# Will this change to a Trainium2 kernel pass its check?

The kernel runs 3 model parts in a row (electra, cnx2, lstm) on the 8 cores of one Trainium2 chip. It is written with Tile and Bass and kept as a source tree under src/, which a build step joins into one file. The check builds it, runs it in the instruction-level simulator with the race detector on, and compares the outputs with a reference. The source before the change passes.

## The change

~~~diff
--- a/src/common/arena.py
+++ b/src/common/arena.py
@@ -21,6 +21,8 @@
             start += nbytes(shape, dtype)
         assert start <= TOTAL, (plan[-1][0], start)
         return start
+    def share(self, name, shape, dtype):
+        self.at[name] = self.nc.dram_tensor(name, list(shape), dtype, addr_space="Shared")
     def __getitem__(self, name):
         return self.at[name]
     def pair_of(self, ap):
--- a/src/common/exchange.py
+++ b/src/common/exchange.py
@@ -10,11 +10,11 @@
         self.sent = Line(env.tc, f"{self.name}_out{len(self.outs) or ''}", env.nc.gpsimd.remote_dma_broadcast_local_sem_inc)
         self.outs.append(self.sent)
         env.transfers.append(self.sent)
-    def send(self, env, dst, src, kind, pattern, **sizes):
+    def send(self, env, dst, src, kind, pattern, shared=False, **sizes):
         if self.renew and self.sent.n:
             self.own(env)
         env.nc.gpsimd.remote_dma_broadcast_einops(dst, src, self.arrived.sem, self.sent.sem, sizes=sizes or None, **{kind: pattern})
-        self.arrived.n += ARRIVED
+        self.arrived.n += ARRIVED * (2 if shared else 1)
         self.sent.n += self.sent.step
         return self.arrived.n
     def close(self, s, dst, src):
--- a/src/common/map.py
+++ b/src/common/map.py
@@ -14,6 +14,7 @@
     work = max(a.stack(bridge, electra.FRONT), a.stack(bridge, electra.BACK), a.stack(state, cnx2.WORK))
     cweights = a.stack(work, cnx2.WEIGHTS)
     assert a.stack(work, lstm.POST) <= cweights
-    end = a.stack(cweights, lstm.RECUR + lstm.STORED)
-    assert end <= TOTAL
+    assert a.stack(cweights, lstm.RECUR) <= TOTAL
+    for t in electra.SHARED + lstm.SHARED:
+        a.share(*t)
 
--- a/src/electra/leave.py
+++ b/src/electra/leave.py
@@ -34,7 +34,7 @@
         i, self.i = self.i, self.i + 1
         a, cols = self.env.arena, slice(128 * i, 128 * i + 128)
         s.need(self.env.nc.gpsimd, "e_y0")
-        self.mail.send(self.env, a["e_y0all"][:, :, cols], a["e_y0"][:, cols], "repeat", "R p f -> S p R f")
+        self.mail.send(self.env, a["e_y0all"][:, :, cols], a["e_y0"][:, cols], "repeat", "R p f -> S p R f", shared=True)
         if i == 3:
             self.mail.close(s, ["e_y0all"], ["e_y0"])
 def store(env):
--- a/src/electra/plan.py
+++ b/src/electra/plan.py
@@ -22,5 +22,6 @@
     ("e_nT", (128, 4, KEEP), BF16), ("e_hid", (128, 16, KEEP), BF16),
 ]
 ROWS = [("e_rows", (1, 6, D), BF16)]
-KEPT = [("e_y0", (KEEP, D), BF16), ("e_y0all", (KEEP, HEADS, D), BF16)]
+KEPT = [("e_y0", (KEEP, D), BF16)]
+SHARED = [("e_y0all", (KEEP, HEADS, D), BF16)]
 
--- a/src/lstm/last.py
+++ b/src/lstm/last.py
@@ -2,12 +2,11 @@
 from concourse.alu_op_type import AluOpType as Op
 from src.common.exchange import Mail
 from src.common.pe import linger, transpose
-from src.lstm.config import SLOTS, UNITS
-from src.lstm.post import HALF, Post
+from src.lstm.config import SLOTS
+from src.lstm.post import Post
 Act = mybir.ActivationFunctionType
-BLOCK = 64
 class Last(Post):
-    banks = {"project": (0, 0), "flip": (0, 1), "up": (0, 0), "turn": ((1, 1), (0, 1), (1, 1)), "down": ((3, 0), (2, 0), (2, 1)), "total": ((3, 1), (0, 0))}
+    banks = {"project": (0, 0), "flip": (0, 1), "up": (0, 0), "turn": ((1, 1), (0, 1), (1, 0)), "down": ((3, 0), (2, 0), (2, 1)), "total": (0, 0)}
     root = "act"
     def __init__(self, *args):
         super().__init__(*args)
@@ -36,6 +35,11 @@
         if end == SLOTS:
             self.note("up", (s.pe, s.pe(mm)))
             s.done(s.pe, s.pe.n, "l_X", "l_wmup")
+    def scale(self):
+        super().scale()
+        a, s, r = self.a, self.s, self.r
+        m = s.dve(self.nc.vector.tensor_scalar_mul(a["l_diag"][0:r, 0:r], a["ident"][0:r, 0:r], a["l_mv"][0:r, self.ring, 2:3]))
+        self.note("diag", (s.dve, m))
     def finish(self):
         a, nc, s, r, i = self.a, self.nc, self.s, self.r, self.ring
         ps, mv = a.banks[self.banks["up"][0]][0:r, self.banks["up"][1], :], a["l_mv"][0:r, i, :]
@@ -43,38 +47,38 @@
         self.need(nc.vector, "up", "scale")
         self.before("turned", nc.vector, 2)
         self.before("hid_read", nc.scalar, 2)
+        self.before("hid_read", nc.vector, 2)
         for e in (nc.scalar, nc.vector):
             self.before("p_sent", e, 2)
-        s.need(nc.vector, "l_sums")
-        z = []
-        for c in cols:
-            zf = s.dve(nc.vector.scalar_tensor_tensor(out=a["l_zf"][0:r, c], in0=a["l_sums"][0:r, c], scalar=mv[:, 0:1], in1=ps[:, c], op0=Op.mult, op1=Op.add))
-            s.dve.hold(nc.vector, zf)
-            z.append(s.dve(nc.vector.tensor_scalar_mul(a["l_z"][0:r, i, c], a["l_zf"][0:r, c], mv[:, 2:3])))
-        s.give(self.banks["up"], s.dve, zf)
-        hid = [self.hidden(m, cols[m], z[m]) for m in range(2)]
+        s.need(nc.vector, "l_sums", "l_bmup")
+        s.need(nc.scalar, "l_bmup")
+        z = [s.dve(nc.vector.scalar_tensor_tensor(out=a["l_z"][0:r, i, c], in0=a["l_sums"][0:r, c], scalar=mv[:, 0:1], in1=ps[:, c], op0=Op.mult, op1=Op.add)) for c in cols]
+        s.give(self.banks["up"], s.dve, z[2])
+        self.need(nc.tensor, "diag")
+        hid = [self.hidden(m, cols[m], z[m]) for m in range(3)]
         self.env.stream.hold(nc.tensor, "l_wmdown")
         banks = [s.take(bank)[0:r, :] for bank in self.banks["down"]]
         for m in range(3):
-            if m == 1:
-                hid.append(self.hidden(2, cols[2], z[2]))
-            s.act.hold(nc.tensor, hid[m])
-            w = a["l_wmdown"][:, m, :].rearrange("p (s n f) -> p n s f", s=8, n=3)
+            hid[m][0].hold(nc.tensor, hid[m][1])
             for n in range(3):
-                mm = nc.tensor.matmul(banks[n].rearrange("p (s f) -> p s f", s=8), lhsT=a["l_hid"][:, i, m, 0:r], rhs=w[:, n], start=m == 0, stop=m == 2)
+                mm = nc.tensor.matmul(banks[n], lhsT=a["l_hid"][:, i, m, 0:r], rhs=a["l_wmdown"][:, m, 512 * n:512 * n + 512], start=m == 0, stop=m == 2)
                 if m == 2:
                     self.leave(n, banks[n], s.pe(mm))
-        s.done(s.pe, s.pe.n, "l_hid", "l_wmdown", "l_z", "ident")
+        s.done(s.pe, s.pe.n, "l_hid", "l_wmdown", "l_z", "l_diag")
         s.done(s.act, s.act.n, "l_hid", "l_bmup", "l_psend")
-        s.done(s.dve, s.dve.n, "l_z", "l_zf", "l_mv", "l_sums", "l_psend")
+        s.done(s.dve, s.dve.n, "l_z", "l_mv", "l_sums", "l_psend", "l_diag", "l_hid")
     def hidden(self, m, cols, z):
         a, nc, s, r, bank = self.a, self.nc, self.s, self.r, self.banks["turn"][m]
-        ps = s.take(bank)[:, 0:r]
+        ps, out, b = s.take(bank)[:, 0:r], a["l_hid"][:, self.ring, m, 0:r], a["l_bmup"][:, m:m + 1]
         s.dve.hold(nc.tensor, z)
-        s.pe.hold(nc.scalar, s.pe(transpose(self.env, ps, a["l_z"][0:r, self.ring, cols], a["ident"][0:r, 0:r])))
-        s.need(nc.scalar, "l_bmup")
-        h = s.act(nc.scalar.activation(a["l_hid"][:, self.ring, m, 0:r], ps, Act.Relu, bias=a["l_bmup"][:, m:m + 1]))
-        s.give(bank, s.act, h)
+        mark = s.pe(transpose(self.env, ps, a["l_z"][0:r, self.ring, cols], a["l_diag"][0:r, 0:r]))
+        if m == 1:
+            s.pe.hold(nc.vector, mark)
+            h = (s.dve, s.dve(nc.vector.tensor_scalar(out=out, in0=ps, scalar1=b, scalar2=0.0, op0=Op.add, op1=Op.max)))
+        else:
+            s.pe.hold(nc.scalar, mark)
+            h = (s.act, s.act(nc.scalar.activation(out, ps, Act.Relu, bias=b)))
+        s.give(bank, *h)
         return h
     def leave(self, n, ps, mark):
         a, nc, s, r = self.a, self.nc, self.s, self.r
@@ -86,25 +90,5 @@
             s.pe.hold(nc.vector, mark)
             line, m = s.dve, s.dve(nc.vector.tensor_copy(out=out, in_=ps))
         s.give(self.banks["down"][n], line, m)
-        line.hold(nc.gpsimd, m)
-        dst = a["l_precv"][0:r, self.g, :, BLOCK * n:BLOCK * n + BLOCK]
-        self.note("precv", (self.p_mail.arrived, self.p_mail.send(self.env, dst, out, "rearrange", "R p (S f) -> S p R f")))
-    def total(self):
-        a, nc, s, g, r = self.a, self.nc, self.s, self.g, self.r
-        linger(self.env, s, (1, 0), (self.p_mail.sent, self.p_mail.sent.n), 1)
-        self.need(nc.tensor, "precv")
-        self.before("o_sent", nc.vector, 2)
-        for h, bank in enumerate(self.banks["total"]):
-            c = slice(HALF * h, HALF * h + HALF)
-            ps = s.take(bank)[0:r, 0:HALF]
-            self.bias(ps, "l_bmd", c)
-            for k in range(8):
-                mm = nc.tensor.matmul(ps, lhsT=a["ident"][0:r, 0:r], rhs=a["l_precv"][0:r, g, k, c], start=False, stop=k == 7)
-            s.pe.hold(nc.vector, s.pe(mm))
-            m = s.dve(nc.vector.tensor_tensor(out=a["l_own"][0:r, self.ring, c], in0=ps, in1=a["l_xo"][0:r, g, c], op=Op.add))
-            s.dve.hold(nc.gpsimd, m)
-            arrived = self.o_mail.send(self.env, a[f"l_out{g}"][0:r, :, c], a["l_own"][0:r, self.ring, c], "repeat", "R p f -> S p R f")
-        s.done(self.o_mail.arrived, arrived, f"l_out{g}")
-        s.done(s.pe, s.pe.n, "l_precv", "ident", "l_bmd", "ones")
-        s.done(s.dve, s.dve.n, "l_own", "l_xo")
+        self.note(f"part{n}_", (line, m))
 
--- a/src/lstm/layer.py
+++ b/src/lstm/layer.py
@@ -11,11 +11,11 @@
 Act = mybir.ActivationFunctionType
 FILL = {
     0: "rows 0, spin 6", 1: "rows 1, spin 6", 2: "rows 2, columns, spin 6", 3: "spin 8", 4: "0.project, spin 2, 0.flip", 5: "bias, gain 0 12, spin 4",
-    6: "sums 0 12", 7: "0.up 0 12", 8: "0.turn, spin 1, 1.project", 9: "1.flip, 0.down 0 1", 10: "0.down 2, spin 4", 11: "1.up 0 6, 2.project 0, spin 4",
+    6: "sums 0 12", 7: "0.up 0 12", 8: "0.turn, spin 1, 1.project", 9: "1.flip, 0.down 0 1", 10: "0.down 2, spin 4", 11: "1.up 0 6, 2.project 0, spin 3",
 }
 LEE = {1: "y0", 2: "y0", 3: "y0", 4: "y0", 5: "0.share_x", 10: "1.share_x", 11: "0.share_parts"}
-TAIL = """2.project 1, 1.up 6 9, 2.flip, 2.share_x, sqrt, 1.up 9 12, 0.total, 0.share_out, spin 2, 1.turn, 1.down 0, 2.up 0 6, 1.down 1, 2.up 6 12,
-    1.down 2, 1.share_parts, 2.finish, 1.total, 1.share_out, 2.total"""
+TAIL = """2.project 1, 1.up 6 9, 2.flip, 2.share_x, sqrt, 1.up 9 12, 0.total, spin 2, 1.turn, 1.down 0 1, 2.up 0 6, 1.down 2, 1.share_parts,
+    0.share_out, 2.up 6 12, 2.finish, 2.share_parts, 1.total, 1.share_out, 2.total, 2.share_out"""
 RESIDUAL = {1: 0, 2: 1, 7: 2}
 STORES = {6: "e_y0all", 7: "l_y1r"}
 class Stages:
--- a/src/lstm/plan.py
+++ b/src/lstm/plan.py
@@ -19,7 +19,7 @@
     ("l_xres", (128, 2, UNITS), F32), ("l_xo", (128, 3, UNITS), F32),
     ("l_st", (128, 2, 6), F32), ("l_stall", (128, 2, 8, 6), F32), ("l_mv", (128, 2, 8), F32),
     ("l_psend", (128, 2, H), BF16), ("l_precv", (128, 3, 8, UNITS), BF16),
-    ("l_own", (128, 2, UNITS), BF16),
+    ("l_own", (128, 2, UNITS), BF16), ("l_diag", (128, 128), BF16),
 ]
-STORED = [(f"l_out{g}", (128, 8, UNITS), BF16) for g in range(3)]
+SHARED = [(f"l_out{g}", (128, 8, UNITS), BF16) for g in range(3)]
 
--- a/src/lstm/post.py
+++ b/src/lstm/post.py
@@ -204,7 +204,7 @@
     def share_out(self):
         r = self.r
         self.need(self.nc.gpsimd, "own")
-        m = self.o_mail.send(self.env, self.a[f"l_out{self.g}"][0:r, :, :], self.a["l_own"][0:r, self.ring, :], "repeat", "R p f -> S p R f")
+        m = self.o_mail.send(self.env, self.a[f"l_out{self.g}"][0:r, :, :], self.a["l_own"][0:r, self.ring, :], "repeat", "R p f -> S p R f", shared=True)
         self.s.done(self.o_mail.arrived, m, f"l_out{self.g}")
         self.note("o_sent", (self.o_mail.sent, self.o_mail.sent.n))
         self.s.done(self.o_mail.sent, self.o_mail.sent.n, "l_own")
~~~

## Review

The diff deletes Last.total in src/lstm/last.py, so Last uses the total of its Post base class, whose share_out the diff also edits. What do the stages of Post in src/lstm/post.py wait for?

~~~text
$ cat -n src/lstm/post.py | sed -n '1,80p'
1	from concourse import bass, mybir
2	from concourse.alu_op_type import AluOpType as Op
3	from src.common import norm
4	from src.common.pe import transpose
5	from src.lstm.config import BATCH, EPS, MID, SLOTS, UNITS, weight_slot
6	Act = mybir.ActivationFunctionType
7	HALF = UNITS // 2
8	RINGS = {"project": (3, 1), "flip": (2, 0), "up": (3, 0), "turn": (2, 1), "down": ((3, 0), (2, 0), (2, 1)), "total": (3, 1)}
9	class Post:
10	    banks, root = RINGS, "pool"
11	    def __init__(self, env, s, g, steps, x_mail, p_mail, o_mail):
12	        self.env, self.s, self.g, self.a, self.nc, self.steps = env, s, g, env.arena, env.nc, steps
13	        self.r, self.ring = BATCH * len(steps), g % 2
14	        self.x_mail, self.p_mail, self.o_mail = x_mail, p_mail, o_mail
15	    def note(self, key, *marks):
16	        self.s.note(f"{key}{self.g}", *marks)
17	    def need(self, engine, *keys):
18	        self.s.need(engine, *(f"{key}{self.g}" for key in keys))
19	    def before(self, key, engine, n=1):
20	        if self.g >= n:
21	            self.s.need(engine, f"{key}{self.g - n}")
22	    def residual(self):
23	        a, g, r, row = self.a, self.g, self.r, BATCH * self.steps[0]
24	        rows = slice(row % 128, row % 128 + r)
25	        src = a["l_y1r"][rows, row // 128, bass.ds(self.env.pid["pool"] % 4 * UNITS, UNITS)]
26	        self.s.need(self.nc.gpsimd, f"l_y1r{row // 128}")
27	        self.before("xo_made", self.nc.gpsimd, 2)
28	        if rows.start:
29	            self.s.pool.hold(self.nc.gpsimd, self.s.pool.n)
30	        self.note("xres", (self.s.pool, self.s.pool(self.nc.gpsimd.tensor_copy(out=a["l_xres"][0:r, self.ring, :], in_=src))))
31	        if rows.start:
32	            self.s.pool.hold(self.nc.gpsimd, self.s.pool.n)
33	        self.s.done(self.s.pool, self.s.pool.n, "l_xres")
34	    def bias(self, ps, name, cols=slice(0, UNITS)):
35	        a = self.a
36	        self.env.stream.hold(self.nc.tensor, name)
37	        self.nc.tensor.matmul(ps, lhsT=a["ones"][0:1, 0:ps.shape[0]], rhs=a[name][:, cols], start=True, stop=False)
38	    def keep(self, step):
39	        a, s, k = self.a, self.s, BATCH * self.steps.index(step)
40	        if k == 0:
41	            self.before("kept_read", self.nc.vector)
42	        m = s.dve(self.nc.vector.tensor_copy(out=a["l_tr"][:, :, k:k + BATCH], in_=a["l_hT"][:, step + 1, :].rearrange("p (c b) -> p c b", b=BATCH)))
43	        self.note("kept", (s.dve, m))
44	        s.done(s.dve, m, "l_tr", "l_hT")
45	    def project(self, part=None):
46	        a, nc, s, g, r = self.a, self.nc, self.s, self.g, self.r
47	        bank, xo = self.banks["project"], a["l_xo"][0:r, g, :]
48	        ps = (a.banks[bank[0]][:, bank[1], :] if part else s.take(bank))[:, 0:UNITS]
49	        if part:
50	            out, h = ps[r - BATCH:r, :], lambda c: a["l_hT"][:, self.steps[-1] + 1, BATCH * c:BATCH * c + BATCH]
51	        else:
52	            n = r if part is None else r - BATCH
53	            out, h = ps[0:n, :], lambda c: a["l_tr"][:, c, 0:n]
54	            self.need(nc.tensor, "kept")
55	        self.env.stream.hold(nc.tensor, "l_wo")
56	        self.bias(out, "l_bo")
57	        for c in range(SLOTS):
58	            mm = nc.tensor.matmul(out, lhsT=h(c), rhs=a["l_wo"][:, weight_slot(c), :], start=False, stop=c == SLOTS - 1)
59	        m = s.pe(mm)
60	        self.note("kept_read", (s.pe, m))
61	        if part == 0:
62	            return
63	        s.pe.hold(nc.vector, m)
64	        self.need(nc.vector, "xres")
65	        self.before("flipped", nc.vector, 2)
66	        self.before("x_sent", nc.vector, 2)
67	        x = [s.dve(nc.vector.tensor_tensor(out=out, in0=ps[0:r, :], in1=a["l_xres"][0:r, self.ring, :], op=Op.add)) for out in (a["l_xs"][0:r, self.ring, :], xo)]
68	        s.give(bank, s.dve, x[1])
69	        self.note("xs", (s.dve, x[0]))
70	        self.note("xo_made", (s.dve, x[1]))
71	        s.dve.hold(nc.vector, x[1])
72	        st = s.dve(nc.vector.bn_stats(out=a["l_st"][0:r, self.ring, :], in_=xo))
73	        self.note("st", (s.dve, st))
74	        s.done(s.pe, m, "l_hT", "l_tr", "l_wo", "l_bo", "ones")
75	        s.done(s.dve, st, "l_xres", "l_xo", "l_st", "l_xs")
76	    def flip(self):
77	        a, nc, s, r = self.a, self.nc, self.s, self.r
78	        ps, xs = s.take(self.banks["flip"]), a["l_xs"][0:r, self.ring, :]
79	        self.need(nc.tensor, "xs")
80	        for h in range(2):
~~~

The same hunk of src/lstm/post.py ends at line 210. What do the later stages, from line 81, take, need, note and release?

~~~text
$ cat -n src/lstm/post.py | sed -n '81,160p'
81	            mm = transpose(self.env, ps[0:HALF, r * h:r * h + r], xs[:, HALF * h:HALF * h + HALF], a["ident"][0:r, 0:r])
82	        m = s.pe(mm)
83	        self.note("flipped", (s.pe, m))
84	        s.pe.hold(nc.scalar, m)
85	        self.before("x_sent", nc.scalar, 2)
86	        out = a["l_xT"][:, self.ring, :, :].rearrange("p h r -> p (h r)")[:, 0:2 * r]
87	        c = s.act(nc.scalar.activation(out, ps[0:HALF, 0:2 * r], Act.Copy))
88	        s.give(self.banks["flip"], s.act, c)
89	        self.note("xT", (s.act, c))
90	        s.done(s.pe, m, "l_xs", "ident")
91	        s.done(s.act, c, "l_xT")
92	    def X(self):
93	        return self.a["l_X"][:, self.ring, :, :].rearrange("p s r -> p (s r)")[:, 0:SLOTS * self.r].rearrange("p (s r) -> p s r", s=SLOTS)
94	    def share_x(self):
95	        a, env, nc, mail, r, i = self.a, self.env, self.nc, self.x_mail, self.r, self.ring
96	        self.need(nc.gpsimd, "st")
97	        self.need(nc.gpsimd, "xT")
98	        mail.send(env, a["l_stall"][0:r, i, :, :], a["l_st"][0:r, i, :], "repeat", "R p f -> S p R f")
99	        x, xT = self.X(), a["l_xT"][:, i, :, :].rearrange("p h r -> p (h r)")
100	        for h in range(2):
101	            m = mail.send(env, x[:, 6 * h:6 * h + 6, :], xT[:, r * h:r * h + r], "repeat", "R (k q) f -> S (q R) k f", k=6, q=16)
102	        self.note("x", (mail.arrived, m))
103	        self.note("x_sent", (mail.sent, mail.sent.n))
104	        if self.g:
105	            mail.close(self.s, ["l_X", "l_stall"], ["l_xT", "l_st"])
106	    def scale(self):
107	        a, nc, s, r, i = self.a, self.nc, self.s, self.r, self.ring
108	        self.need(nc.vector, "x")
109	        m = norm.row_scale(self.env, s, a["l_stall"][0:r, i, :, :].rearrange("p r f -> p (r f)"), 8, a["l_mv"][0:r, i, :], EPS, root=self.root)
110	        self.note("scale", (s.dve if self.root == "act" else s.pool, m))
111	        s.done(s.dve, s.dve.n, "l_stall", "l_mv")
112	        s.done(s.pool, s.pool.n, "l_mv", "half")
113	        s.done(s.act, s.act.n, "l_mv")
114	    def up(self, first, end):
115	        a, nc, s, r, i, bank, ks = self.a, self.nc, self.s, self.r, self.ring, self.banks["up"], range(first, end)
116	        if first == 0:
117	            self.scale()
118	        ps = (s.take(bank) if ks[0] == 0 else a.banks[bank[0]][:, bank[1], :])[0:r, 0:MID]
119	        self.need(nc.tensor, "x")
120	        s.need(nc.tensor, "l_wmup")
121	        x = self.X()
122	        for k in ks:
123	            mm = nc.tensor.matmul(ps, lhsT=x[:, k, :], rhs=a["l_wmup"][:, k, :], start=k == 0, stop=k == SLOTS - 1)
124	        if ks[-1] != SLOTS - 1:
125	            return
126	        m = s.pe(mm)
127	        s.pe.hold(nc.vector, m)
128	        self.need(nc.vector, "scale")
129	        s.need(nc.vector, "l_sums")
130	        self.before("turned", nc.vector, 2)
131	        z, mv = a["l_zf"][0:r, :], a["l_mv"][0:r, i, :]
132	        m2 = s.dve(nc.vector.scalar_tensor_tensor(out=z, in0=a["l_sums"][0:r, :], scalar=mv[:, 0:1], in1=ps, op0=Op.mult, op1=Op.add))
133	        s.give(self.banks["up"], s.dve, m2)
134	        s.dve.hold(nc.vector, m2)
135	        z = s.dve(nc.vector.tensor_scalar_mul(a["l_z"][0:r, i, :], z, mv[:, 2:3]))
136	        self.note("z", (s.dve, z))
137	        s.done(s.pe, m, "l_X", "l_wmup")
138	        s.done(s.dve, z, "l_z", "l_zf", "l_mv", "l_sums")
139	    def turn(self):
140	        a, nc, s, r, i = self.a, self.nc, self.s, self.r, self.ring
141	        ps = s.take(self.banks["turn"])[:, 0:3 * r].rearrange("p (m r) -> p m r", m=3)
142	        self.need(nc.tensor, "z")
143	        for m in range(3):
144	            mm = transpose(self.env, ps[:, m, :], a["l_z"][0:r, i, 128 * m:128 * m + 128], a["ident"][0:r, 0:r])
145	        mark = s.pe(mm)
146	        self.note("turned", (s.pe, mark))
147	        s.pe.hold(nc.scalar, mark)
148	        s.need(nc.scalar, "l_bmup")
149	        self.before("hid_read", nc.scalar, 2)
150	        for m in range(3):
151	            h = s.act(nc.scalar.activation(a["l_hid"][:, i, m, 0:r], ps[:, m, :], Act.Relu, bias=a["l_bmup"][:, m:m + 1]))
152	            self.note(f"hid{m}_", (s.act, h))
153	        s.give(self.banks["turn"], s.act, h)
154	        s.done(s.pe, mark, "l_z", "ident")
155	        s.done(s.act, h, "l_hid", "l_bmup")
156	    def down(self, *ns):
157	        a, nc, s, r, i = self.a, self.nc, self.s, self.r, self.ring
158	        self.env.stream.hold(nc.tensor, "l_wmdown")
159	        for e in (nc.scalar, nc.vector):
160	            self.before("p_sent", e, 2)
~~~

The diff edits share_out at line 204 of src/lstm/post.py. What do the stages just before it wait for and send?

~~~text
$ cat -n src/lstm/post.py | sed -n '161,225p'
161	        for n in ns:
162	            bank = self.banks["down"][n]
163	            ps = s.take(bank)[0:r, :]
164	            for m in range(3):
165	                self.need(nc.tensor, f"hid{m}_")
166	                mm = nc.tensor.matmul(ps, lhsT=a["l_hid"][:, i, m, 0:r], rhs=a["l_wmdown"][:, m, 512 * n:512 * n + 512], start=m == 0, stop=m == 2)
167	            m = s.pe(mm)
168	            out = a["l_psend"][0:r, i, 512 * n:512 * n + 512]
169	            if n:
170	                s.pe.hold(nc.scalar, m)
171	                mark = (s.act, s.act(nc.scalar.activation(out, ps, Act.Copy)))
172	            else:
173	                s.pe.hold(nc.vector, m)
174	                mark = (s.dve, s.dve(nc.vector.tensor_copy(out=out, in_=ps)))
175	            self.note(f"part{n}_", mark)
176	            s.give(bank, *mark)
177	        self.note("hid_read", (s.pe, m))
178	        s.done(s.pe, s.pe.n, "l_hid", "l_wmdown")
179	        s.done(s.act, s.act.n, "l_psend")
180	        s.done(s.dve, s.dve.n, "l_psend")
181	    def share_parts(self):
182	        r = self.r
183	        for n in range(3):
184	            self.need(self.nc.gpsimd, f"part{n}_")
185	        m = self.p_mail.send(self.env, self.a["l_precv"][0:r, self.g, :, :], self.a["l_psend"][0:r, self.ring, :], "rearrange", "R p (S f) -> S p R f")
186	        self.note("precv", (self.p_mail.arrived, m))
187	        self.s.done(self.p_mail.arrived, m, "l_precv")
188	        self.note("p_sent", (self.p_mail.sent, self.p_mail.sent.n))
189	        self.s.done(self.p_mail.sent, self.p_mail.sent.n, "l_psend")
190	    def total(self):
191	        a, nc, s, g, r = self.a, self.nc, self.s, self.g, self.r
192	        ps = s.take(self.banks["total"])[0:r, 0:UNITS]
193	        self.bias(ps, "l_bmd")
194	        self.need(nc.tensor, "precv")
195	        for k in range(8):
196	            mm = nc.tensor.matmul(ps, lhsT=a["ident"][0:r, 0:r], rhs=a["l_precv"][0:r, g, k, :], start=False, stop=k == 7)
197	        m = s.pe(mm)
198	        s.pe.hold(nc.vector, m)
199	        self.before("o_sent", nc.vector, 2)
200	        self.note("own", (s.dve, s.dve(nc.vector.tensor_tensor(out=a["l_own"][0:r, self.ring, :], in0=ps, in1=a["l_xo"][0:r, g, :], op=Op.add))))
201	        s.give(self.banks["total"], s.dve, s.dve.n)
202	        s.done(s.pe, m, "l_precv", "ident", "l_bmd", "ones")
203	        s.done(s.dve, s.dve.n, "l_own", "l_xo")
204	    def share_out(self):
205	        r = self.r
206	        self.need(self.nc.gpsimd, "own")
207	        m = self.o_mail.send(self.env, self.a[f"l_out{self.g}"][0:r, :, :], self.a["l_own"][0:r, self.ring, :], "repeat", "R p f -> S p R f")
208	        self.s.done(self.o_mail.arrived, m, f"l_out{self.g}")
209	        self.note("o_sent", (self.o_mail.sent, self.o_mail.sent.n))
210	        self.s.done(self.o_mail.sent, self.o_mail.sent.n, "l_own")
211	    def store(self):
212	        row = BATCH * self.steps[0]
213	        self.nc.sync.dma_start(out=self.env.outs[2][row:row + self.r, :], in_=self.a[f"l_out{self.g}"][0:self.r, :, :].rearrange("p r f -> p (r f)"))
~~~

The diff changes several parts of src/lstm/last.py. What does the file before the change hold around the hunks: share_x and up?

~~~text
$ cat -n src/lstm/last.py | sed -n '1,80p'
1	from concourse import mybir
2	from concourse.alu_op_type import AluOpType as Op
3	from src.common.exchange import Mail
4	from src.common.pe import linger, transpose
5	from src.lstm.config import SLOTS, UNITS
6	from src.lstm.post import HALF, Post
7	Act = mybir.ActivationFunctionType
8	BLOCK = 64
9	class Last(Post):
10	    banks = {"project": (0, 0), "flip": (0, 1), "up": (0, 0), "turn": ((1, 1), (0, 1), (1, 1)), "down": ((3, 0), (2, 0), (2, 1)), "total": ((3, 1), (0, 0))}
11	    root = "act"
12	    def __init__(self, *args):
13	        super().__init__(*args)
14	        self.second = Mail(self.env, "l_x2")
15	    def share_x(self):
16	        a, env, r, i = self.a, self.env, self.r, self.ring
17	        x, xT = self.X(), a["l_xT"][:, i, :, :].rearrange("p h r -> p (h r)")
18	        half = lambda mail, h: mail.send(env, x[:, 6 * h:6 * h + 6, :], xT[:, r * h:r * h + r], "repeat", "R (k q) f -> S (q R) k f", k=6, q=16)
19	        self.need(self.nc.gpsimd, "xT", "st")
20	        half(self.x_mail, 0)
21	        m = self.x_mail.send(env, a["l_stall"][0:r, i, :, :], a["l_st"][0:r, i, :], "repeat", "R p f -> S p R f")
22	        self.note("x", (self.x_mail.arrived, m))
23	        self.note("x_sent", (self.x_mail.sent, self.x_mail.sent.n))
24	        self.note("xb", (self.second.arrived, half(self.second, 1)))
25	    def up(self, first, end):
26	        a, nc, s, bank, x = self.a, self.nc, self.s, self.banks["up"], self.X()
27	        if first == 0:
28	            self.scale()
29	            linger(self.env, s, (1, 0), s.board[f"x_sent{self.g}"][0], 2)
30	        else:
31	            self.need(nc.tensor, "xb")
32	        self.need(nc.tensor, "x")
33	        ps = (s.take(bank) if first == 0 else a.banks[bank[0]][:, bank[1], :])[0:self.r, 0:384]
34	        for k in range(first, end):
35	            mm = nc.tensor.matmul(ps, lhsT=x[:, k, :], rhs=a["l_wmup"][:, k, :], start=k == 0, stop=k == SLOTS - 1)
36	        if end == SLOTS:
37	            self.note("up", (s.pe, s.pe(mm)))
38	            s.done(s.pe, s.pe.n, "l_X", "l_wmup")
39	    def finish(self):
40	        a, nc, s, r, i = self.a, self.nc, self.s, self.r, self.ring
41	        ps, mv = a.banks[self.banks["up"][0]][0:r, self.banks["up"][1], :], a["l_mv"][0:r, i, :]
42	        cols = [slice(128 * m, 128 * m + 128) for m in range(3)]
43	        self.need(nc.vector, "up", "scale")
44	        self.before("turned", nc.vector, 2)
45	        self.before("hid_read", nc.scalar, 2)
46	        for e in (nc.scalar, nc.vector):
47	            self.before("p_sent", e, 2)
48	        s.need(nc.vector, "l_sums")
49	        z = []
50	        for c in cols:
51	            zf = s.dve(nc.vector.scalar_tensor_tensor(out=a["l_zf"][0:r, c], in0=a["l_sums"][0:r, c], scalar=mv[:, 0:1], in1=ps[:, c], op0=Op.mult, op1=Op.add))
52	            s.dve.hold(nc.vector, zf)
53	            z.append(s.dve(nc.vector.tensor_scalar_mul(a["l_z"][0:r, i, c], a["l_zf"][0:r, c], mv[:, 2:3])))
54	        s.give(self.banks["up"], s.dve, zf)
55	        hid = [self.hidden(m, cols[m], z[m]) for m in range(2)]
56	        self.env.stream.hold(nc.tensor, "l_wmdown")
57	        banks = [s.take(bank)[0:r, :] for bank in self.banks["down"]]
58	        for m in range(3):
59	            if m == 1:
60	                hid.append(self.hidden(2, cols[2], z[2]))
61	            s.act.hold(nc.tensor, hid[m])
62	            w = a["l_wmdown"][:, m, :].rearrange("p (s n f) -> p n s f", s=8, n=3)
63	            for n in range(3):
64	                mm = nc.tensor.matmul(banks[n].rearrange("p (s f) -> p s f", s=8), lhsT=a["l_hid"][:, i, m, 0:r], rhs=w[:, n], start=m == 0, stop=m == 2)
65	                if m == 2:
66	                    self.leave(n, banks[n], s.pe(mm))
67	        s.done(s.pe, s.pe.n, "l_hid", "l_wmdown", "l_z", "ident")
68	        s.done(s.act, s.act.n, "l_hid", "l_bmup", "l_psend")
69	        s.done(s.dve, s.dve.n, "l_z", "l_zf", "l_mv", "l_sums", "l_psend")
70	    def hidden(self, m, cols, z):
71	        a, nc, s, r, bank = self.a, self.nc, self.s, self.r, self.banks["turn"][m]
72	        ps = s.take(bank)[:, 0:r]
73	        s.dve.hold(nc.tensor, z)
74	        s.pe.hold(nc.scalar, s.pe(transpose(self.env, ps, a["l_z"][0:r, self.ring, cols], a["ident"][0:r, 0:r])))
75	        s.need(nc.scalar, "l_bmup")
76	        h = s.act(nc.scalar.activation(a["l_hid"][:, self.ring, m, 0:r], ps, Act.Relu, bias=a["l_bmup"][:, m:m + 1]))
77	        s.give(bank, s.act, h)
78	        return h
79	    def leave(self, n, ps, mark):
80	        a, nc, s, r = self.a, self.nc, self.s, self.r
~~~

Those lines showed the marks of Post: scale at line 109 takes its mark from norm.row_scale, and finish in src/lstm/last.py held for it at line 43. The new scale override reads l_mv column 2 on nc.vector with no hold of that mark. Which engine writes column 2 last in row_scale, and does anything there wait for it?

~~~text
$ cat -n src/common/norm.py | sed -n '1,50p'
1	from concourse import mybir
2	from concourse.alu_op_type import AluOpType as Op
3	Act = mybir.ActivationFunctionType
4	STAT = 6
5	def row_chunk_stats(env, s, stats, i, x):
6	    return s.dve(env.nc.vector.bn_stats(out=stats[:, STAT * i:STAT * i + STAT], in_=x))
7	def row_scale(env, s, stats, chunks, mv, eps, root="act"):
8	    nc, dve = env.nc, s.dve
9	    dve.hold(nc.vector, dve.n)
10	    m = dve(nc.vector.bn_aggr(out=mv[:, 0:2], in_=stats[:, 0:STAT * chunks]))
11	    if root == "act":
12	        dve.hold(nc.scalar, m)
13	        s.need(nc.scalar, "eps5")
14	        m = s.act(nc.scalar.activation(mv[:, 1:2], mv[:, 1:2], Act.Sqrt, bias=env.eps(eps, mv.shape[0])))
15	        s.act.hold(nc.vector, m)
16	        return dve(nc.vector.reciprocal(mv[:, 2:3], mv[:, 1:2]))
17	    dve.hold(nc.vector, m)
18	    m = dve(nc.vector.tensor_scalar(out=mv[:, 1:2], in0=mv[:, 1:2], scalar1=eps, scalar2=None, op0=Op.add))
19	    dve.hold(nc.gpsimd, m)
20	    s.need(nc.gpsimd, "half")
21	    return s.pool(nc.gpsimd.tensor_tensor(out=mv[:, 2:3], in0=mv[:, 1:2], in1=env.arena["half"][0:mv.shape[0], 0:1], op=Op.pow))
22	def row_normal(env, s, out, x, mv):
23	    return s.dve(env.nc.vector.tensor_scalar(out=out, in0=x, scalar1=mv[:, 0:1], scalar2=mv[:, 2:3], op0=Op.subtract, op1=Op.mult))
~~~

The reads of src/lstm/post.py and src/lstm/last.py showed that transpose comes from src/common/pe.py, and the diff now hands it l_diag in place of ident. Does transpose multiply by its last operand, and what does linger do with a mark?

~~~text
$ cat -n src/common/pe.py | sed -n '1,50p'
1	def spin(env, s, bank, n):
2	    a, ps = env.arena, s.take(bank)
3	    for _ in range(n):
4	        for j in range(4):
5	            env.nc.tensor.matmul(ps[32 * j:32 * j + 32, :], lhsT=a["ones"][:, 0:32], rhs=a["zeros"][:], start=True, stop=True)
6	def linger(env, s, bank, sent, n):
7	    sent[0].hold(env.nc.tensor, sent[1])
8	    spin(env, s, bank, n)
9	def transpose(env, out, src, ident):
10	    return env.nc.tensor.matmul(out, lhsT=src, rhs=ident, start=True, stop=True)
~~~

The earlier reads did not show the stage order, which the diff changes in src/lstm/layer.py through TAIL. In which order do the stages of groups 0, 1 and 2 issue, and which groups are Last?

~~~text
$ cat -n src/lstm/layer.py | sed -n '1,80p'
1	from concourse import mybir
2	from src.common import tables
3	from src.common.exchange import Mail
4	from src.common.pe import linger, spin
5	from src.electra import leave
6	from src.lstm import prepare, rows
7	from src.lstm.config import STEPS, TILES
8	from src.lstm.last import Last
9	from src.lstm.post import Post
10	from src.lstm.recur import Recurrence
11	Act = mybir.ActivationFunctionType
12	FILL = {
13	    0: "rows 0, spin 6", 1: "rows 1, spin 6", 2: "rows 2, columns, spin 6", 3: "spin 8", 4: "0.project, spin 2, 0.flip", 5: "bias, gain 0 12, spin 4",
14	    6: "sums 0 12", 7: "0.up 0 12", 8: "0.turn, spin 1, 1.project", 9: "1.flip, 0.down 0 1", 10: "0.down 2, spin 4", 11: "1.up 0 6, 2.project 0, spin 4",
15	}
16	LEE = {1: "y0", 2: "y0", 3: "y0", 4: "y0", 5: "0.share_x", 10: "1.share_x", 11: "0.share_parts"}
17	TAIL = """2.project 1, 1.up 6 9, 2.flip, 2.share_x, sqrt, 1.up 9 12, 0.total, 0.share_out, spin 2, 1.turn, 1.down 0, 2.up 0 6, 1.down 1, 2.up 6 12,
18	    1.down 2, 1.share_parts, 2.finish, 1.total, 1.share_out, 2.total"""
19	RESIDUAL = {1: 0, 2: 1, 7: 2}
20	STORES = {6: "e_y0all", 7: "l_y1r"}
21	class Stages:
22	    def __init__(self, env, s, posts, y0):
23	        self.env, self.s, self.posts, self.share = env, s, posts, y0
24	    def __call__(self, names):
25	        for name, *args in (n.split() for n in names.split(",") if n.strip()):
26	            tile, _, what = name.rpartition(".")
27	            getattr(self.posts[int(tile)] if tile else self, what)(*map(int, args))
28	    def spin(self, n):
29	        spin(self.env, self.s, (1, 0), n)
30	    def rows(self, t):
31	        rows.turn(self.env, self.s, t)
32	    def columns(self):
33	        prepare.mlp_columns(self.env, self.s)
34	    def bias(self):
35	        prepare.mlp_bias(self.env, self.s)
36	    def gain(self, a, b):
37	        prepare.mlp_gain(self.env, self.s, range(a, b))
38	    def sums(self, a, b):
39	        prepare.mlp_sums(self.env, self.s, range(a, b), (2, 1))
40	    def sqrt(self):
41	        tables.warm(self.env, self.s, Act.Sqrt)
42	    def y0(self):
43	        self.share.quarter(self.s)
44	def run(env, s, loads):
45	    mails = {n: Mail(env, f"l_{n}") for n in ("x0", "x1", "p0", "p1", "p2", "o0", "o1", "o2")}
46	    posts = [(Last if g == 2 else Post)(env, s, g, steps, mails[f"x{g % 2}"], mails[f"p{g}"], mails[f"o{g}"]) for g, steps in enumerate(TILES)]
47	    rec, y0 = Recurrence(env, s), leave.Share(env)
48	    stages = Stages(env, s, posts, y0)
49	    tables.warm(env, s, Act.Sigmoid)
50	    rows.gather(env, s)
51	    for i in range(STEPS):
52	        step(env, s, rec, posts, i, stages)
53	        env.stream.issue(s, loads[i] if i < len(loads) else [], gate=(s.dve, rec.copied))
54	        if i in STORES:
55	            s.done(s.dve, rec.copied, STORES[i])
56	    rec.close()
57	    rec.mails[(STEPS - 1) % 2].arrived.hold(env.nc.tensor, rec.arrived[STEPS])
58	    stages(TAIL)
59	    s.settle(env.nc.scalar, *(p.o_mail.arrived for p in posts), y0.mail.arrived)
60	    return posts
61	def step(env, s, rec, posts, i, stages):
62	    nc = env.nc
63	    if i == 0:
64	        env.stream.hold(nc.tensor, "l_bin", "l_wback")
65	        s.need(nc.tensor, "l_start", "l_win")
66	        rec.bias(0)
67	        rec.gates_h(0, stop=False)
68	        s.need(nc.tensor, "y1t_first0")
69	        rec.gates_x(0, range(0, 3))
70	        s.need(nc.tensor, "y1t_first1")
71	        rec.ready = s.pe(rec.gates_x(0, range(3, 6), stop=True))
72	        s.need(nc.tensor, "y1t")
73	    else:
74	        rec.gates_h(i)
75	        for e in (nc.vector, nc.gpsimd):
76	            rec.mails[(i - 1) % 2].arrived.hold(e, rec.arrived[i])
77	        next(p for p in posts if i - 1 in p.steps).keep(i - 1)
78	        stages(LEE.get(i, ""))
79	    rec.cell(i)
80	    if i + 1 < STEPS:
~~~

The diff moves e_y0all and the l_out tiles into shared DRAM and adds share in src/common/arena.py. Which lines over the whole of src/ name these tiles, the lists that place them, the arrival count, or hold, need and done?

~~~text
$ grep -rnE 'e_y0all|l_out|STORED|SHARED|KEPT|ARRIVED|\.at\b|def (hold|need|done|give|take|note|own|close|share|stack|pair_of|rest|send)|l_diag|"ident"|barrier' src
src/electra/rows.py:54:        nc.tensor.matmul(bank[half], lhsT=a["ident"][0:KEEP, 0:KEEP], rhs=a["e_res"][:, cols], start=True, stop=False)
src/electra/rows.py:63:    s.done(pe, pe.n, "e_mixR", "e_wo", "e_res", "e_rows", "ident")
src/electra/plan.py:25:KEPT = [("e_y0", (KEEP, D), BF16), ("e_y0all", (KEEP, HEADS, D), BF16)]
src/electra/leave.py:8:    nc, a, ident, col, pe, act, dve, xb = env.nc, env.arena, env.arena["ident"], env.arena["col_a"], s.pe, s.act, s.dve, env.arena["c_xb"]
src/electra/leave.py:37:        self.mail.send(self.env, a["e_y0all"][:, :, cols], a["e_y0"][:, cols], "repeat", "R p f -> S p R f")
src/electra/leave.py:39:            self.mail.close(s, ["e_y0all"], ["e_y0"])
src/electra/leave.py:42:    al = a["e_y0all"]
src/electra/ffn.py:12:    nc, a, ident, col, pe, act, dve = env.nc, env.arena, env.arena["ident"], env.arena["col_a"], s.pe, s.act, s.dve
src/electra/attend.py:11:    nc, a, ident, mix = env.nc, env.arena, env.arena["ident"], env.arena["e_mixT"]
src/electra/qkv.py:8:    nc, a, ident = env.nc, env.arena, env.arena["ident"]
src/cnx2/response.py:7:def share(env, s, b, mail):
src/cnx2/plan.py:7:SHARED = [("c_xb", (128, KT, WIN), BF16)]
src/cnx2/plan.py:17:KEPT = [("c_y1", (128, 2, HK * OWN), BF16), ("y1all", (128, 2, 8, HK * OWN), BF16), ("y1t", (128, KT, POS), BF16)]
src/cnx2/conv.py:66:def share(env, s, mails):
src/cnx2/finish.py:26:            mm = nc.tensor.matmul(bank[:, 0:PART], lhsT=a["ident"][:], rhs=a["c_recv"][:, h, r, :], start=r == 0, stop=r == 7)
src/cnx2/finish.py:44:    s.done(s.pe, s.pe.n, "ident", "c_recv")
src/cnx2/prepare.py:14:        m = s.dve(nc.vector.tensor_tensor(out=a[f"c_diag{b}"][:, KT * j:KT * j + KT, :], in0=repeat(a["ident"][:], KT),
src/cnx2/prepare.py:17:    s.done(s.dve, m, f"c_diag{b}", f"c_colb{b}", "ident")
src/common/arena.py:15:        self.at = {}
src/common/arena.py:17:    def stack(self, start, plan):
src/common/arena.py:20:            self.at[name] = t
src/common/arena.py:25:        return self.at[name]
src/common/arena.py:26:    def pair_of(self, ap):
src/common/lines.py:11:    def hold(self, engine, mark):
src/common/lines.py:17:    def done(self, line, mark, *names):
src/common/lines.py:34:    def close_lines(self):
src/common/lines.py:38:    def note(self, name, *marks):
src/common/lines.py:40:    def need(self, engine, *names):
src/common/lines.py:48:    def give(self, bank, line, mark):
src/common/lines.py:50:    def take(self, bank):
src/common/stream.py:9:        self.env, self.at, self.own, self.here, self.waits = env, 0, 0, {}, {}
src/common/stream.py:16:            slot, turn = self.at % RING, self.at // RING
src/common/stream.py:17:            self.at += 1
src/common/stream.py:39:    def hold(self, engine, *names, first=None):
src/common/constants.py:4:    ("ident", (128, 128), BF16), ("ones", (128, 128), BF16), ("mean32", (128, 128), F32), ("zeros", (128, 512), BF16),
src/common/constants.py:8:    masks.make_identity(env.nc, env.arena["ident"][:])
src/common/columns.py:15:    m = s.pe(nc.tensor.transpose(ps, a[stage][0:rows, :], a["ident"][0:rows, 0:rows]))
src/common/columns.py:21:    s.done(s.pe, s.pe.n, stage, "ident", a.banks[bank[0]][:])
src/common/exchange.py:2:ARRIVED = 16
src/common/exchange.py:6:        self.arrived = Line(env.tc, f"{name}_in", ARRIVED, fresh=True)
(78 lines in all)
~~~

With root "act", row_scale ends at norm.py:16 with reciprocal on the vector engine and waits for it nowhere; transpose is a true matmul, so l_diag scales; group 2 alone is Last. The grep stopped at 40 of 78 lines. In src/common/lines.py, does an instruction through a line wait for the one before it on the same engine, and what does done do with a DRAM name?

~~~text
$ cat -n src/common/lines.py | sed -n '1,70p'
1	from contextlib import contextmanager
2	from src.common.waits import Waits
3	class Line:
4	    def __init__(self, tc, name, step=1, fresh=False):
5	        self.sem, self.step, self.n, self.name = tc.alloc_semaphore(name, fresh=fresh), step, 0, name
6	        self.wait = Waits(self.sem)
7	    def __call__(self, inst):
8	        inst.then_inc(self.sem, self.step)
9	        self.n += self.step
10	        return self.n
11	    def hold(self, engine, mark):
12	        self.wait(engine, mark)
13	class Section:
14	    def __init__(self, env, done):
15	        self.env, self.done_at, self.board, self.credit, self.settled = env, done, {}, {}, set()
16	        self.pe, self.act, self.dve, self.pool = env.lines
17	    def done(self, line, mark, *names):
18	        whole = [self.env.arena[n][:] if isinstance(n, str) else self.env.arena.pair_of(n) for n in names]
19	        self.done_at.setdefault((line.sem, mark), []).extend(whole)
20	    def settle(self, engine, *keep):
21	        last, kept = {}, {line.sem.num for line in (*self.env.lines, *keep)}
22	        for line in self.env.transfers:
23	            if line.n and line.sem.num not in kept:
24	                last[line.sem.num] = (line.sem, line.n)
25	                self.settled.add(line.sem.num)
26	        for sem, mark in self.env.stream.ends():
27	            last[sem.num] = (sem, mark)
28	        for sem, mark in last.values():
29	            engine.wait_ge(sem, mark)
30	        dropped = [self.done_at.pop(key) for key in list(self.done_at) if key[0].num in last]
31	        listed = {t.tensor.name for tensors in self.done_at.values() for t in tensors}
32	        bare = {t.tensor.name: t for tensors in dropped for t in tensors if t.tensor.name not in listed}
33	        self.done_at.setdefault((self.pe.sem, self.pe.n), []).extend(bare.values())
34	    def close_lines(self):
35	        for line in (*self.env.lines, *self.env.transfers):
36	            if line.n and line.sem.num not in self.settled:
37	                self.done_at.setdefault((line.sem, line.n), [])
38	    def note(self, name, *marks):
39	        self.board[name] = marks
40	    def need(self, engine, *names):
41	        for name in names:
42	            for line, mark in self.board[name]:
43	                line.hold(engine, mark)
44	    def meet(self, *engines):
45	        for engine in engines:
46	            for line in self.env.lines:
47	                line.hold(engine, line.n)
48	    def give(self, bank, line, mark):
49	        self.credit[bank] = (line, mark)
50	    def take(self, bank):
51	        if bank in self.credit:
52	            line, mark = self.credit.pop(bank)
53	            line.hold(self.env.nc.tensor, mark)
54	        return self.env.arena.banks[bank[0]][:, bank[1], :]
55	@contextmanager
56	def section(env, name):
57	    done = {}
58	    with env.tc.tile_critical(name=name, done=done):
59	        sec = Section(env, done)
60	        yield sec
61	        sec.close_lines()
~~~

Within row_scale, the norm.py lines put a hold before each dependent vector read except after the last reciprocal, whereas the new scale override in the diff adds a dependent read with no hold. Do the pages on the chip say whether reads after writes on one engine need a semaphore, and how shared DRAM counts arrivals?

~~~text
$ grep -rnE 'same.engine|own engine|pipelin|in.order|Shared|shared' docs
(library or docs, not printed)
~~~

Lines.py showed that a line call does not wait, and that done resolves a name to arena[n][:]. The docs grep pointed to docs/trainium-docs/engines/02-vector-engine.md lines 313 to 325 on dependent vector instructions, and gave nothing on arrival counts for shared DRAM. Is a vector read after a vector write, as a per-partition scalar operand, unordered without a semaphore?

~~~text
$ cat -n docs/trainium-docs/engines/02-vector-engine.md | sed -n '313,340p'
(library or docs, not printed)
~~~

The docs grep left the arrival count of a shared destination open, and src/common/exchange.py in the diff doubles it for shared=True. Do the libraries refuse a remote send into a tensor of address space Shared, or use a different increment for it?

~~~text
$ grep -rnE '"Shared".*(remote|dma|peer|pair)|(remote|broadcast|peer|pair|sem).*[^_]Shared|is_shared|shared_dst|same.engine|SameEngine' lib/concourse
(library or docs, not printed)
~~~

The vector-engine page (02-vector-engine.md:325) gives a measurement from trn2 with ordering left relaxed, as it is by default: a [P,1] result of tensor_reduce that the very next DVE op takes as its per-partition scalar comes out stale if no semaphore is between the two. A semaphore, one DVE op in between, or NEURON_RT_DBG_FORCE_STRICT_ORDERING=1 cures it, and raw bass has to write the semaphore itself. The library grep showed pair-Shared HBM modelled, but not the arrival count of a remote send into it, so that stays open. Does the check report the unheld read of l_mv in the new scale?

## Verdict

1. The change moves e_y0all and l_out to Shared DRAM with doubled arrivals, returns group 2 to Post's share_parts, total and share_out, and folds the row scale into l_diag.
2. Before, finish (last.py:43) held nc.vector for the "scale" mark before line 53 read l_mv column 2.
3. Now Last.scale calls super().scale(). Its last vector instruction is the reciprocal into mv[:, 2:3] (norm.py:16, root "act"). post.py:110-113 then makes just a note and done entries. The next nc.vector instruction, tensor_scalar_mul into l_diag, reads l_mv column 2 as pointer scalar. lines.py:7-12 shows that a line call increments and does not wait. The "scale" hold in finish comes later. The measurement on the vector-engine page is of a similar pair, with tensor_reduce as the writer, no semaphore between and ordering left relaxed. This weighs most and should fire.
4. transpose is a matmul (pe.py:10), so l_diag does scale; finish holds "diag" on nc.tensor first.
5. hid[1] comes from nc.vector; its mark is held on that line before matmul m=1. The bank credit goes to the same line.
6. l_own: 0.share_out precedes 2.total in TAIL, so o_sent0 exists (post.py:199, 209). l_psend: 0.share_parts runs at step 11, before 2.finish needs p_sent0.
7. Open: whether the doubled arrivals reach a Shared destination, and who still reads e_y0all in leave.py. Neither was read; both weigh less than step 3.

Forecast: data race.

## The check

~~~text
tile_stack_electra_cnx2_lstm.py: 43 modules, 1856 lines
E   concourse.bass_interp.WorkerRaceCondition: Worker process crashed during simulation: 4 (exit code 1), 7 (exit code 1)
E   Worker 4 raised bass_rust.RaceCondition: Single-core race (core 3)
E   READ(timed_kernel/l_mv_220) without proper synchronization with prior op WRITE(timed_kernel/l_mv_220) which is DVE instruction #244, but this READ is only synchronized with DVE instructions through #243.
E   Prior Instruction I-3615 : DVE Reciprocal wait:S[act]>=142 out=[dt.float32@timed_kernel/l_mv_220_set+2:[[16, 128], [1, 1]]] in=[dt.float32@timed_kernel/l_mv_220_set+1:[[16, 128], [1, 1]]]  update:S[dve]++1 layer=timed_kernel
E   Current Instruction I-3616 : DVE TensorScalarPtr out=[dt.bfloat16@timed_kernel/l_diag_224_set:[[128, 128], [1, 128]]] in=[dt.bfloat16@timed_kernel/ident_96_set:[[128, 128], [1, 128]], dt.float32@timed_kernel/l_mv_220_set+2:[[16, 128], [1, 1]]] op0=AluOpType.mult reverse0=False op1=AluOpType.bypass reverse1=False apply_transpose=False is_tensor_scalar_addr=False is_scalar_tensor_tensor=False is_tensor_tensor_scan=False negate_second_output=False  update:S[dve]++1 layer=timed_kernel
E   Prior WRITE AP: PhysicalAccessPattern(ap=[[16, 128], [1, 1]], offset=2, dtype=dt.float32, dynamic_ap_info=None, memref='timed_kernel/l_mv_220', memsetref='timed_kernel/l_mv_220_set', shape_register=None, bass_ap=None)
E   Current READ AP: PhysicalAccessPattern(ap=[[16, 128], [1, 1]], offset=2, dtype=dt.float32, dynamic_ap_info=None, memref='timed_kernel/l_mv_220', memsetref='timed_kernel/l_mv_220_set', shape_register=None, bass_ap=None)
E   Shadow view of prior WRITE:1757
E   Shadow view of current READ:1757
E   Prior Instruction Traceback:
E     File "test_sim_stack_electra_cnx2_lstm.py", line 1161, in test_tile_stack_electra_cnx2_lstm
E       _rtest()
E     File "test_sim_stack_electra_cnx2_lstm.py", line 867, in test_tile_stack_electra_cnx2_lstm
E       _ret = tile_stack_electra_cnx2_lstm_kernel(tc, ins, outs)
E     File "src/main.py:13, in tile_stack_electra_cnx2_lstm_kernel
E       schedule__run(common_env__Env(tc, ins, outs))
E     File "src/schedule.py:38, in schedule__run
E       posts = lstm_layer__run(env, s, [lstm_loads__mlp_small(env) + wo[0:2], wo[2:5], wo[5:8], up[3:5], up[5:8], md[0:2], md[2:4], md[4:6]])
E     File "src/lstm/layer.py:58, in lstm_layer__run
E       stages(lstm_layer__TAIL)
E     File "src/lstm/layer.py:27, in __call__
E       getattr(self.posts[int(tile)] if tile else self, what)(*map(int, args))
E     File "src/lstm/last.py:27, in up
E       self.scale()
E     File "src/lstm/last.py:39, in scale
E       super().scale()
E     File "src/lstm/post.py:109, in scale
E       m = common_norm__row_scale(self.env, s, a["l_stall"][0:r, i, :, :].rearrange("p r f -> p (r f)"), 8, a["l_mv"][0:r, i, :], lstm_config__EPS, root=self.root)
E     File "src/common/norm.py:16, in common_norm__row_scale
E       return dve(nc.vector.reciprocal(mv[:, 2:3], mv[:, 1:2]))
E   Current Instruction Traceback:
E     File "test_sim_stack_electra_cnx2_lstm.py", line 1161, in test_tile_stack_electra_cnx2_lstm
E       _rtest()
E     File "test_sim_stack_electra_cnx2_lstm.py", line 867, in test_tile_stack_electra_cnx2_lstm
E       _ret = tile_stack_electra_cnx2_lstm_kernel(tc, ins, outs)
E     File "src/main.py:13, in tile_stack_electra_cnx2_lstm_kernel
E       schedule__run(common_env__Env(tc, ins, outs))
E     File "src/schedule.py:38, in schedule__run
E       posts = lstm_layer__run(env, s, [lstm_loads__mlp_small(env) + wo[0:2], wo[2:5], wo[5:8], up[3:5], up[5:8], md[0:2], md[2:4], md[4:6]])
E     File "src/lstm/layer.py:58, in lstm_layer__run
...
E     File "src/lstm/last.py:41, in scale
E       m = s.dve(self.nc.vector.tensor_scalar_mul(a["l_diag"][0:r, 0:r], a["ident"][0:r, 0:r], a["l_mv"][0:r, self.ring, 2:3]))
E   caused by RuntimeError: in instruction I-3616: OpDebugInfo(OpDebugInfoData { op_name: None, tensorizer_id: None, filename: Some("tile_stack_electra_cnx2_lstm.py"), lineno: Some(1510), bass_funcname: Some("lstm_last__Last.scale"), kernel_name: Some("test_tile_stack_electra_cnx2_lstm:timed_kernel"), 
E   (The other workers' errors are in this exception's `raised`, and on stderr.)
1 failed
~~~

## Finding the cause

The check confirmed the race: the DVE read in the new scale at src/lstm/last.py:41 is ordered just through instruction #243, while the reciprocal of src/common/norm.py:16 is #244. Does a hold of the "scale" mark on nc.vector ahead of that read cure it, and does the rest of the change then pass?

The race detector names l_mv on core 3: DVE Reciprocal I-3615 writes column 2, and DVE TensorScalarPtr I-3616 reads it while synchronized through DVE instruction #243 alone; the write is #244. The writer is src/common/norm.py:16, the last instruction of row_scale, reached from src/lstm/post.py:109. The reader is the tensor_scalar_mul that the change added at src/lstm/last.py:41, directly after super().scale(). Post.scale notes the reciprocal's mark as "scale" at post.py:110 and waits for it nowhere; a line call increments and does not wait (src/common/lines.py:7-10). The wait for "scale" in finish comes later in program order, so it no longer precedes the first reader of column 2.

~~~diff
--- a/src/lstm/last.py
+++ b/src/lstm/last.py
@@ -37,6 +37,7 @@
             s.done(s.pe, s.pe.n, "l_X", "l_wmup")
     def scale(self):
         super().scale()
+        self.need(self.nc.vector, "scale")
         a, s, r = self.a, self.s, self.r
         m = s.dve(self.nc.vector.tensor_scalar_mul(a["l_diag"][0:r, 0:r], a["ident"][0:r, 0:r], a["l_mv"][0:r, self.ring, 2:3]))
         self.note("diag", (s.dve, m))
~~~

The race on l_mv between the reciprocal and the l_diag multiply should be gone, since nc.vector waits for the "scale" mark first. The check likely passes; what remains unread is the arrival count for the Shared destinations and the readers of e_y0all.

~~~text
tile_stack_electra_cnx2_lstm.py: 43 modules, 1857 lines
Relative error of output 0 in the simulator: 4.166e-03
Relative error of output 1 in the simulator: 5.172e-03
Relative error of output 2 in the simulator: 6.201e-03
1 passed
~~~

## Why

In the changed kernel, Last.scale in src/lstm/last.py calls super().scale(), whose last vector instruction is the reciprocal into l_mv column 2 (src/common/norm.py:16). The next vector instruction, the added tensor_scalar_mul into l_diag, reads that column, and the wait for the "scale" mark came later, in finish. The race detector raised RaceCondition on core 3: the read was synchronized with DVE instructions through #243, while the write was #244. Adding self.need(self.nc.vector, "scale") directly after super().scale(), with the rest of the change kept, gave a passing run, which isolates the missing wait as the cause.

To carry away: in these runs, a vector read of l_mv column 2 directly behind its vector write, with no wait between, raced, while reads behind a wait for the "scale" mark held.

Read before the verdict: src/lstm/post.py:1-80, src/lstm/post.py:81-160, src/lstm/post.py:161-225, src/lstm/last.py:1-80, src/common/norm.py:1-50, src/common/pe.py:1-50, src/lstm/layer.py:1-80, src/common/lines.py:1-70, docs/trainium-docs/engines/02-vector-engine.md:313-340.
